# Will this change to a Trainium2 kernel pass its check?

The kernel runs 3 model parts in a row (lintf, moonenc, read2) on the 8 cores of one Trainium2 chip. It is written with Tile and Bass and kept as a source tree under src/, which a build step joins into one file. The check builds it, runs it in the instruction-level simulator with the race detector on, and compares the outputs with a reference. The source before the change passes.

## The change

~~~diff
--- a/src/common/arena.py
+++ b/src/common/arena.py
@@ -16,7 +16,7 @@
     "lintf.sums": (5, 6, 7, 5),
     "lintf.qkv": (2, 3), "lintf.heads": 5,
     "lintf.rows": 4,
-    "lintf.scores": 6, "lintf.state": 7,
+    "lintf.scores": (6, 2), "lintf.state": 7,
     "lintf.mix": (0, 1, 4),
     "lintf.project": (2, 3), "lintf.norm2": (0, 1),
     "lintf.up": (0, 1, 2, 3, 4, 5, 6, 7), "lintf.down": (0, 1, 2, 3),
--- a/src/lintf/attend.py
+++ b/src/lintf/attend.py
@@ -95,8 +95,8 @@
     scores.keep(k, t, 2)
     qkv.rows(k, t, 5)
     scores.keep(k, t, 3)
+    mix.divide(k, t, 0)
     scores.keep(k, t, 4)
-    mix.divide(k, t, 0)
     scores.keep(k, t, 5)
     mix.divide(k, t, 1)
     mix.divide(k, t, 2)
--- a/src/lintf/scores.py
+++ b/src/lintf/scores.py
@@ -1,18 +1,18 @@
 from src.common.arena import PSUM
 from src.common.core import Alu
-from src.lintf.config import HEAD
-BANK, STATE = PSUM["lintf.scores"], PSUM["lintf.state"]
+from src.lintf.config import HEAD, TILES
+BANKS, STATE = PSUM["lintf.scores"], PSUM["lintf.state"]
 PAIRS = 2
 def multiply(k, t, i):
     nc, odd = k.nc, i % 2
     nc.tensor.wait_ge(k.val_a, i + 1)
     if i == 0:
         nc.tensor.wait_ge(k.e0, 1)
-    nc.tensor.wait_ge(k.score_d, i)
+    nc.tensor.wait_ge(k.score_d, i if i < TILES - 1 else 0)
     for h in range(2):
         for n, j in enumerate(range(i - odd, i + 1)):
             at = 128 * ((1 + odd) * h + n)
-            put = nc.tensor.matmul(k.banks[BANK][:, at:at + 128], t.qkT[:, 2, 128 * j:128 * j + 128], t.qkT[:, h, 128 * i:128 * i + 128],
+            put = nc.tensor.matmul(k.banks[BANKS[i // (TILES - 1)]][:, at:at + 128], t.qkT[:, 2, 128 * j:128 * j + 128], t.qkT[:, h, 128 * i:128 * i + 128],
                                    start=True, stop=True)
     put.then_inc(k.score, 1)
     if i < 2 * PAIRS:
@@ -32,7 +32,7 @@
 def keep(k, t, i):
     width = 128 * (1 + i % 2)
     k.nc.vector.wait_ge(k.score, i + 1)
-    src = k.banks[BANK][:, :2 * width].rearrange("p (h t) -> p h t", h=2)
+    src = k.banks[BANKS[i // (TILES - 1)]][:, :2 * width].rearrange("p (h t) -> p h t", h=2)
     mask = k.const.mask[:, 256 - width:].unsqueeze(1).to_broadcast([128, 2, width])
     k.nc.vector.tensor_tensor(t.sT[:, i, :, :width], src, mask, op=Alu.mult).then_inc(k.score_d, 1)
 
--- a/src/schedule.py
+++ b/src/schedule.py
@@ -23,7 +23,7 @@
     fold.selectors(k, lt)
     own.prepare(k)
     out, up, down = lintf_plan.later_loads(lt, ins)
-    weights.run("load_lintf", [lintf_plan.own_loads(lt, ins, k.nc.sync.partition_id()), out, up, constants.late_loads(k.const, ins), moonenc_plan.angle_loads(mt, ins), moonenc_plan.qkvo_loads(mt, ins, 0)])
+    weights.run("load_lintf", [lintf_plan.own_loads(lt, ins, k.nc.sync.partition_id()), out, up, constants.late_loads(k.const, ins), moonenc_plan.angle_loads(mt, ins)])
     lintf.attend_and_share(k, lt)
     constants.turn_late(k)
     lintf.project_and_share(k, lt)
@@ -33,25 +33,25 @@
     (up0, dn0), (up1, dn1) = (moonenc_plan.mlp_loads(mt, ins, l) for l in range(2))
     weights.run("load_table0", [tables[:2]], pace=1)
     table.run(k, rt, 0)
-    weights.run("load_down", [down, tables[6:8], tables[10:11]], pace=2)
+    weights.run("load_down", [down, moonenc_plan.qkvo_loads(mt, ins, 0), tables[10:11]], pace=2)
     lintf.expand_and_share(k, lt, 8)
     lintf.finish(k, lt, 4, lintf.rest(k, lt, 0, 4, 0))
-    weights.run("load_moon0", [up0], pace=3)
+    weights.run("load_table3", [tables[6:8], tables[8:9]], pace=3)
     moonenc.enter_and_share(k, mt, 0, lt.y0[0], lintf.rest(k, lt, 0, 0, 4, mt.x))
     table.run(k, rt, 3)
-    weights.run("load_table4", [tables[8:10], dn0], pace=4)
+    weights.run("load_table4", [tables[9:10], up0], pace=4)
     moonenc.attend_and_share(k, mt, 0, 4)
     y0 = lintf.keep_rows(k, lt, 0)
     table.run(k, rt, 4)
     moonenc.finish(k, mt, 0, lintf.rest(k, lt, 4, 4, 0))
-    weights.run("load_moon1", [moonenc_plan.qkvo_loads(mt, ins, 1), tables[4:6], tables[11:], dn1], pace=5)
+    weights.run("load_moon1", [dn0, moonenc_plan.qkvo_loads(mt, ins, 1), tables[4:6], tables[11:]], pace=5)
     moonenc.enter_and_share(k, mt, 1, mt.x, lintf.rest(k, lt, 8, 4, 1))
     table.run(k, rt, 2)
     moonenc.attend_and_share(k, mt, 1, 4, lambda: lintf.share_rest(k, lt))
     weights.run("load_up1", [up1], pace=6)
     read2.clear(k, rt)
     table.run(k, rt, 5)
-    weights.run("load_table1", [read2_plan.mlp_loads(rt, ins), tables[2:3]], pace=7)
+    weights.run("load_table1", [dn1, read2_plan.mlp_loads(rt, ins), tables[2:3]], pace=7)
     moonenc.finish(k, mt, 1, read2.fold(k, rt, lintf.totals(k, lt)))
     y0 = lintf.keep_rows(k, lt, 1, y0)
     read2.enter_and_share(k, rt, mt)
~~~

## Review

No result has been printed yet. The change moves the last index of lintf.scores to PSUM bank 2 and reorders weight loads in src/schedule.py. What stands in src/lintf/attend.py from line 80 to its end, where the change swaps keep 4 and divide 0?

~~~text
$ cat -n src/lintf/attend.py | sed -n '80,118p'
80	    fold.weights(k, t, 2)
81	    norm1.stats(k, t, 0)
82	    norm1.stats(k, t, 1)
83	    fold.low_parts(k, t)
84	    norm1.stats(k, t, 2)
85	    norm1.stats(k, t, 3)
86	    qkv.rows(k, t, 0)
87	    norm1.stats(k, t, 4)
88	    qkv.rows(k, t, 1)
89	    norm1.stats(k, t, 5)
90	    qkv.rows(k, t, 2)
91	    qkv.rows(k, t, 3)
92	    scores.keep(k, t, 0)
93	    qkv.rows(k, t, 4)
94	    scores.keep(k, t, 1)
95	    scores.keep(k, t, 2)
96	    qkv.rows(k, t, 5)
97	    scores.keep(k, t, 3)
98	    scores.keep(k, t, 4)
99	    mix.divide(k, t, 0)
100	    scores.keep(k, t, 5)
101	    mix.divide(k, t, 1)
102	    mix.divide(k, t, 2)
103	def pool(k, t):
104	    k.nc.gpsimd.memset(t.va[:, :, :, HEAD:], 1.0).then_inc(k.e0, 1)
105	    for i in range(6):
106	        norm1.parts(k, t, i)
107	def finish(k, t, done):
108	    c, n = k.const, k.norm
109	    counts(done, (k.stat, 6), (k.rsq, 30), (k.scaled, 6), (k.shift, 6), (k.e0, 1), (k.mm_a, 3), (k.top, 6), (k.val, 6), (k.val_a, 6), (k.score, 6), (k.e3, 4),
110	           (k.pv_a, 2), (k.score_d, 6), (k.low, 6))
111	    done[(k.flip, 9)] = [*t.x, t.mix, c.ident]
112	    done[(k.mm, 6)] = [t.xT, t.w_g, t.rows, t.pairs]
113	    done[(k.e1, 3)] = [t.g_row, t.b_row, t.b_qkv, t.b6, t.sel, c.ones, *t.w]
114	    done[(k.e2, 4)] = [t.g_cols, t.high, t.low]
115	    done[(k.exp, 6)] = [t.e, t.one]
116	    done[(k.pv, 3)] = [t.sT, t.va, t.qk, t.qkT, t.state, t.six, c.mask]
117	    done[(k.pv_d, 3)] = [n.st, n.mv, n.root, n.power, n.shift]
118	    done[(k.flip_a, 9)] = [t.mixT, *k.banks]
~~~

The vector engine runs keep 3, keep 4, divide 0, keep 5 on lines 97 to 100. How do multiply, keep and keep_state wait and which bank does each touch?

~~~text
$ cat -n src/lintf/scores.py | sed -n '1,37p'
1	from src.common.arena import PSUM
2	from src.common.core import Alu
3	from src.lintf.config import HEAD
4	BANK, STATE = PSUM["lintf.scores"], PSUM["lintf.state"]
5	PAIRS = 2
6	def multiply(k, t, i):
7	    nc, odd = k.nc, i % 2
8	    nc.tensor.wait_ge(k.val_a, i + 1)
9	    if i == 0:
10	        nc.tensor.wait_ge(k.e0, 1)
11	    nc.tensor.wait_ge(k.score_d, i)
12	    for h in range(2):
13	        for n, j in enumerate(range(i - odd, i + 1)):
14	            at = 128 * ((1 + odd) * h + n)
15	            put = nc.tensor.matmul(k.banks[BANK][:, at:at + 128], t.qkT[:, 2, 128 * j:128 * j + 128], t.qkT[:, h, 128 * i:128 * i + 128],
16	                                   start=True, stop=True)
17	    put.then_inc(k.score, 1)
18	    if i < 2 * PAIRS:
19	        for h in range(2):
20	            add(k, t, i, h)
21	def add(k, t, i, h):
22	    if i == 2:
23	        k.nc.tensor.wait_ge(k.pv_a, 1)
24	    rows = slice(HEAD * h, HEAD * h + HEAD)
25	    put = k.nc.tensor.matmul(k.banks[STATE][rows, :HEAD + 1], t.qk[:, i % 3, 256 + HEAD * h:256 + HEAD * h + HEAD], t.va[:, i, h, :],
26	                             start=i % 2 == 0, stop=i % 2 == 1)
27	    if h == 1:
28	        put.then_inc(k.e3, 1)
29	def keep_state(k, t, p):
30	    k.nc.scalar.wait_ge(k.e3, 2 * p + 2)
31	    k.nc.scalar.copy(t.state[:, p, :], k.banks[STATE][:, :HEAD + 1]).then_inc(k.pv_a, 1)
32	def keep(k, t, i):
33	    width = 128 * (1 + i % 2)
34	    k.nc.vector.wait_ge(k.score, i + 1)
35	    src = k.banks[BANK][:, :2 * width].rearrange("p (h t) -> p h t", h=2)
36	    mask = k.const.mask[:, 256 - width:].unsqueeze(1).to_broadcast([128, 2, width])
37	    k.nc.vector.tensor_tensor(t.sT[:, i, :, :width], src, mask, op=Alu.mult).then_inc(k.score_d, 1)
~~~

The vector order of src/lintf/attend.py places qkv.rows among the score keeps. Which banks does src/lintf/qkv.py use, in particular bank 2 that the change gives to score index 5, and on what do its steps wait?

~~~text
$ cat -n src/lintf/qkv.py | sed -n '1,48p'
1	from src.common.arena import PSUM
2	from src.common import flips
3	from src.common.core import Act, Alu
4	from src.lintf.config import HEAD, KT
5	BANKS, HEADS = PSUM["lintf.qkv"], PSUM["lintf.heads"]
6	def project(k, t, i):
7	    k.nc.tensor.wait_ge(k.flip_a, i + 1)
8	    if i >= 2:
9	        k.nc.tensor.wait_ge(k.top, i - 1)
10	    for n in range(KT):
11	        k.nc.tensor.matmul(k.banks[BANKS[i % 2]][:, :384], t.xT[:, n, 128 * i:128 * i + 128], t.w_g[:, n].rearrange("p j c -> p (j c)"),
12	                           start=n == 0, stop=False)
13	def complete(k, t, i):
14	    if i == 0:
15	        k.nc.tensor.wait_ge(k.e2, 4)
16	    k.nc.tensor.wait_ge(k.shift, i + 1)
17	    k.nc.tensor.matmul(k.banks[BANKS[i % 2]][:, :384], t.rows[:, i, :], t.pairs[:], start=False, stop=True).then_inc(k.mm, 1)
18	def low(k, t, i):
19	    k.nc.scalar.wait_ge(k.mm, i + 1)
20	    k.nc.scalar.wait_ge(k.rsq, 5 * i + 5)
21	    k.nc.scalar.activation(t.e[:, i % 3, :], k.banks[BANKS[i % 2]][:, :256], Act.Relu, bias=t.one[:], scale=k.norm.shift[:, i:i + 1]).then_inc(k.low, 1)
22	def exp(k, t, i):
23	    e = t.e[:, i % 3, :]
24	    k.nc.scalar.wait_ge(k.low, i + 1)
25	    k.nc.scalar.activation(e, e, Act.Exp, scale=-1.0).then_inc(k.exp, 1)
26	def rows(k, t, i):
27	    nc, ps, root = k.nc, k.banks[BANKS[i % 2]], k.norm.root[:, i:i + 1]
28	    nc.vector.wait_ge(k.exp, i + 1)
29	    if i >= 3:
30	        nc.vector.wait_ge(k.val, i - 2)
31	        nc.vector.wait_ge(k.e3, i - 2)
32	    e = t.e[:, i % 3, :].rearrange("p (j h e) -> p j h e", j=2, h=2)
33	    z = ps[:, :256].rearrange("p (j h e) -> p j h e", j=2, h=2)
34	    for j, dst in enumerate(heads_of(t, i)):
35	        nc.vector.scalar_tensor_tensor(dst, z[:, j], root, e[:, j], op0=Alu.mult, op1=Alu.max)
36	    src = ps[:, 256:384].rearrange("p (h e) -> p h e", h=2)
37	    nc.vector.tensor_scalar(t.va[:, i, :, :HEAD], src, root, None, op0=Alu.mult).then_inc(k.top, 1)
38	def heads_of(t, i):
39	    blocks = t.qk[:, i % 3, :]
40	    return blocks[:, :384].rearrange("p (h e) -> p h e", h=2)[:, :, :HEAD], blocks[:, 256:].rearrange("p (h e) -> p h e", h=2)
41	def flip(k, t, i):
42	    k.nc.tensor.wait_ge(k.top, i + 1)
43	    k.nc.tensor.wait_ge(k.val_a, i)
44	    flips.flip(k, HEADS, [t.qk[:, i % 3, 128 * j:128 * j + 128] for j in range(3)], 128).then_inc(k.val, 1)
45	def keep(k, t, i):
46	    k.nc.scalar.wait_ge(k.val, i + 1)
47	    src = k.half(HEADS)[:, :384].rearrange("p (j t) -> p j t", j=3)
48	    flips.copy_out(k.nc.scalar, t.qkT[:, :, 128 * i:128 * i + 128], src).then_inc(k.val_a, 1)
~~~

The printed lines of src/lintf/attend.py do not cover the loads. In what order does src/schedule.py issue the weight loads and the compute that reads them?

~~~text
$ cat -n src/schedule.py | sed -n '1,65p'
1	from src.common import constants, core, norms, own, stream
2	from src.lintf import fold
3	from src.lintf import layer as lintf
4	from src.lintf import plan as lintf_plan
5	from src.moonenc import layer as moonenc
6	from src.moonenc import plan as moonenc_plan
7	from src.read2 import layer as read2
8	from src.read2 import plan as read2_plan
9	from src.read2 import table
10	def run(tc, ins, outs):
11	    k = core.Core(tc)
12	    k.const, k.norm, k.own = constants.place(k), norms.place(k), own.place(k)
13	    lt, mt, rt = lintf_plan.place(k), moonenc_plan.place(k), read2_plan.place(k)
14	    with tc.manual_schedule():
15	        program(k, lt, mt, rt, ins, outs)
16	    k.close()
17	def program(k, lt, mt, rt, ins, outs):
18	    weights = stream.Stream(k)
19	    tables = read2_plan.table_loads(rt, ins)
20	    weights.run("load_first", lintf_plan.first_loads(lt, ins), queues=lintf_plan.FIRST_QUEUES)
21	    norms.prepare(k)
22	    constants.prepare(k)
23	    fold.selectors(k, lt)
24	    own.prepare(k)
25	    out, up, down = lintf_plan.later_loads(lt, ins)
26	    weights.run("load_lintf", [lintf_plan.own_loads(lt, ins, k.nc.sync.partition_id()), out, up, constants.late_loads(k.const, ins), moonenc_plan.angle_loads(mt, ins), moonenc_plan.qkvo_loads(mt, ins, 0)])
27	    lintf.attend_and_share(k, lt)
28	    constants.turn_late(k)
29	    lintf.project_and_share(k, lt)
30	    lintf.fold_up(k, lt)
31	    moonenc.heads(k, mt)
32	    moonenc.tables(k, mt)
33	    (up0, dn0), (up1, dn1) = (moonenc_plan.mlp_loads(mt, ins, l) for l in range(2))
34	    weights.run("load_table0", [tables[:2]], pace=1)
35	    table.run(k, rt, 0)
36	    weights.run("load_down", [down, tables[6:8], tables[10:11]], pace=2)
37	    lintf.expand_and_share(k, lt, 8)
38	    lintf.finish(k, lt, 4, lintf.rest(k, lt, 0, 4, 0))
39	    weights.run("load_moon0", [up0], pace=3)
40	    moonenc.enter_and_share(k, mt, 0, lt.y0[0], lintf.rest(k, lt, 0, 0, 4, mt.x))
41	    table.run(k, rt, 3)
42	    weights.run("load_table4", [tables[8:10], dn0], pace=4)
43	    moonenc.attend_and_share(k, mt, 0, 4)
44	    y0 = lintf.keep_rows(k, lt, 0)
45	    table.run(k, rt, 4)
46	    moonenc.finish(k, mt, 0, lintf.rest(k, lt, 4, 4, 0))
47	    weights.run("load_moon1", [moonenc_plan.qkvo_loads(mt, ins, 1), tables[4:6], tables[11:], dn1], pace=5)
48	    moonenc.enter_and_share(k, mt, 1, mt.x, lintf.rest(k, lt, 8, 4, 1))
49	    table.run(k, rt, 2)
50	    moonenc.attend_and_share(k, mt, 1, 4, lambda: lintf.share_rest(k, lt))
51	    weights.run("load_up1", [up1], pace=6)
52	    read2.clear(k, rt)
53	    table.run(k, rt, 5)
54	    weights.run("load_table1", [read2_plan.mlp_loads(rt, ins), tables[2:3]], pace=7)
55	    moonenc.finish(k, mt, 1, read2.fold(k, rt, lintf.totals(k, lt)))
56	    y0 = lintf.keep_rows(k, lt, 1, y0)
57	    read2.enter_and_share(k, rt, mt)
58	    read2.gate_and_share(k, rt, 6)
59	    weights.run("load_table1b", [tables[3:4]], pace=8)
60	    table.run(k, rt, 1, range(4))
61	    read2.sum_and_share(k, rt)
62	    table.run(k, rt, 1, range(4, 8))
63	    halves = [(y0[:, 512 * c:512 * c + 512], outs[0][:, 512 * c:512 * c + 512]) for c in range(2)]
64	    read2.read_and_share(k, rt, halves, (mt.y1[:], outs[1]), 8)
65	    read2.finish(k, rt, outs[2], 12)
~~~

The change moves qkvo_loads of layer 0 to load_down, up0 to load_table4, dn0 to load_moon1 and dn1 to load_table1. Where does src/moonenc/plan.py place those tiles?

~~~text
$ cat -n src/moonenc/plan.py | sed -n '1,57p'
1	from src.common.core import BF, F32
2	from src.moonenc.config import KP
3	def place(k):
4	    rows = [(f"w_{n}{l}", "moon", 3328 * j, (KP, 4, 416), BF) for j, n in enumerate("qkv") for l in range(2)]
5	    rows += [(f"w_o{l}", "moon", 9984, (52, 8, 416), BF) for l in range(2)]
6	    for l in range(2):
7	        at = 16640 + 24960 * l
8	        rows += [
9	            (f"w_up{l}", "moon", at, (KP + 1, 4, 1664), BF),
10	            (f"w_dn{l}", "moon", at + 13312, (128, 13, 416), BF),
11	            (f"b_dn{l}", "moon", at + 24128, (1, 416), BF),
12	        ]
13	    return k.arena.place_all("moon", rows + [
14	        ("pT", "live", 0, (128, 4608), BF),
15	        ("turn", "flip", 46400, (96, 4, 8, 16, 2), F32),
16	        ("out", "live", 4096, (52, 8, 3, 96), BF),
17	        ("vB", "flip", 46400, (52, 768), BF),
18	        ("gT", "live", 0, (128, 13, 96), BF),
19	        ("got", "live", 17952, (128, 8, 3, 96), BF),
20	        ("kB", "flip", 51200, (128, 768), BF),
21	        ("qB", "flip", 52736, (128, 768), BF),
22	        ("V", "flip", 54304, (128, 6, 53), BF),
23	        ("mix", "flip", 50496, (128, 6, 52), BF),
24	        ("mixT", "live", 9856, (52, 8, 96), BF),
25	        ("hd_k", "mail", 832, (96, 8, 52), BF),
26	        ("hd_q", "mail", 1664, (96, 8, 52), BF),
27	        ("mixA", "live", 11392, (52, 8, 96), BF),
28	        ("h", "live", 12928, (96, 416), BF),
29	        ("hT", "live", 24896, (128, 4, 96), BF),
30	        ("x", "live", 22848, (96, 416), F32),
31	        ("nm", "live", 24512, (128, 6), BF),
32	        ("inv", "live", 24544, (128, 6), F32),
33	        ("tab", "live", 24576, (96, 2, 16, 2), F32),
34	        ("raw", "live", 22848, (128, 6, 2, 16), BF),
35	        ("y1", "live", 12928, (96, 416), BF),
36	    ])
37	def weight(t, name, l):
38	    return getattr(t, f"{name}{l}")
39	def qkvo_loads(t, ins, l):
40	    out = []
41	    for n in "kqv":
42	        w = weight(t, f"w_{n}", l)
43	        out.append((w, w[:], ins[f"moonenc_w_{n}"][l].rearrange("(p k) n -> p k n", p=KP)))
44	    w = weight(t, "w_o", l)
45	    return out + [(w, w[:], ins["moonenc_w_o"][l].rearrange("(h e) n -> e h n", h=8))]
46	def mlp_loads(t, ins, l):
47	    up, dn, bd = (weight(t, n, l) for n in ("w_up", "w_dn", "b_dn"))
48	    src, parts = ins["moonenc_w_up"][l].rearrange("(p k) n -> p k n", p=KP), [slice(416 * c, 416 * c + 416) for c in range(4)]
49	    return [
50	        *((up, up[:KP, :, cols], src[:, :, cols]) for cols in parts),
51	        (up, up[KP:, 3, :], ins["moonenc_b_up"][l].rearrange("(o n) -> o n", o=1)),
52	    ], [
53	        (dn, dn[:], ins["moonenc_w_down"][l].rearrange("(k p) n -> p k n", p=128)),
54	        (bd, bd[:], ins["moonenc_b_down"][l].rearrange("(o n) -> o n", o=1)),
55	    ]
56	def angle_loads(t, ins):
57	    return [(t.raw, t.raw[:, :, j, :], ins[n].rearrange("(i p) n -> p i n", p=128)) for j, n in enumerate(("moonenc_cos", "moonenc_sin"))]
~~~

moonenc/plan.py lines 52 to 54 show that dn0 is the loads of w_dn0 and b_dn0; the change issues dn0 in load_moon1, which stands after moonenc.finish of layer 0 on lines 46 and 47 of schedule.py. What does finish in src/moonenc/layer.py compute?

~~~text
$ cat -n src/moonenc/layer.py | sed -n '1,27p'
1	from src.common import exchange
2	from src.moonenc import attend, enter, prepare, tail
3	from src.moonenc.config import HEAD
4	def tables(k, t):
5	    prepare.tables(k, t)
6	def heads(k, t):
7	    prepare.heads(k, t)
8	def enter_and_share(k, t, l, rows, beside=None):
9	    with exchange.open_(k, 1, t.got) as cc:
10	        enter.run(k, t, l, rows, beside)
11	        gain = exchange.scatter(cc, 0, t.got[:HEAD], t.out[:], "R e S n t -> S e R n t")
12	        exchange.arrived(cc, 0, gain, t.got)
13	def attend_and_share(k, t, l, idle, between=None):
14	    if between:
15	        attend.run(k, t, l, idle)
16	        between()
17	        with exchange.open_(k, 1, t.mixA) as cc:
18	            share(k, t, cc)
19	        return
20	    with exchange.open_(k, 1, t.mixA) as cc:
21	        attend.run(k, t, l, idle)
22	        share(k, t, cc)
23	def share(k, t, cc):
24	    gain = exchange.scatter(cc, 0, t.mixA[:], t.mixT[:], "R e S t -> S e R t")
25	    exchange.arrived(cc, 0, gain, t.mixA)
26	def finish(k, t, l, beside):
27	    tail.run(k, t, l, beside)
~~~

In moonenc/plan.py line 10 places w_dn0 and line 11 b_dn0, and line 37 hands tiles out through weight. Which lines in src read w_dn and b_dn, so that the stage reading dn0 can be fixed in program order?

~~~text
$ grep -rnE 'w_dn|b_dn|w_up|plan\.weight|weight\(' src
src/main.py:9:        "read2_w_gate": cols, "read2_w_up": cols, "read2_w_down": rows,
src/moonenc/tail.py:15:        done[(k.mm, 2)] = [weight(t, "w_o", l), t.mixA]
src/moonenc/tail.py:18:        done[(k.mm, 5)] = [weight(t, "w_up", l)]
src/moonenc/tail.py:21:        done[(k.mm, 7)] = [weight(t, "w_dn", l), weight(t, "b_dn", l), t.gT, c.ones]
src/moonenc/mlp.py:9:    w, (first, last) = weight(t, "w_up", l), GROUPS[g]
src/moonenc/mlp.py:29:    w = weight(t, "w_dn", l)
src/moonenc/mlp.py:32:        product(k, out, [row_of_ones(k, OWN, weight(t, "b_dn", l)[:, cols])], last=False)
src/moonenc/plan.py:9:            (f"w_up{l}", "moon", at, (KP + 1, 4, 1664), BF),
src/moonenc/plan.py:10:            (f"w_dn{l}", "moon", at + 13312, (128, 13, 416), BF),
src/moonenc/plan.py:11:            (f"b_dn{l}", "moon", at + 24128, (1, 416), BF),
src/moonenc/plan.py:37:def weight(t, name, l):
src/moonenc/plan.py:42:        w = weight(t, f"w_{n}", l)
src/moonenc/plan.py:44:    w = weight(t, "w_o", l)
src/moonenc/plan.py:47:    up, dn, bd = (weight(t, n, l) for n in ("w_up", "w_dn", "b_dn"))
src/moonenc/plan.py:48:    src, parts = ins["moonenc_w_up"][l].rearrange("(p k) n -> p k n", p=KP), [slice(416 * c, 416 * c + 416) for c in range(4)]
src/moonenc/enter.py:10:    w = weight(t, ("w_k", "w_q")[n], l)
src/moonenc/enter.py:14:    w = weight(t, "w_v", l)
src/moonenc/enter.py:75:        done[(k.mm, 2)] = [weight(t, "w_k", l), weight(t, "w_q", l)]
src/moonenc/enter.py:76:        done[(k.val, 2)] = [weight(t, "w_v", l)]
src/moonenc/outproj.py:9:    w = weight(t, "w_o", l)
src/read2/gate.py:48:        put = product(k, out, [(t.w_dn[:, m, 128 * kk:128 * kk + 128], t.hidT[:, m, :]) for m in range(2)])
src/read2/gate.py:70:        done[(k.pv, 2)] = [t.w_dn, t.hidT]
src/read2/plan.py:15:        ("w_dn", "moon", 20480, (96, 2, 640), BF),
src/read2/plan.py:50:    for j, n in enumerate(("w_gate", "w_up")):
src/read2/plan.py:55:    return out + [(t.w_dn, t.w_dn[:, :, :576], src), (t.w_dn, t.w_dn[:, :, 576:], src[:, :, 512:])]
src/lintf/mlp.py:10:        put = k.nc.tensor.matmul(out, t.w_up[:, 4 * turn + kk, m * 128:m * 128 + 128], t.h2A[turn][:, 4 * c:4 * c + 4, kk, :],
src/lintf/mlp.py:24:    steps = [(t.hidT[:, kk, i, :], t.w_dn[:, kk, :FIRST]) for kk in range(4)]
src/lintf/mlp.py:52:        done[(k.pv_d, 3)] += [*t.h2A, t.w_up, t.b_up, t.hidT, t.w_dn, k.const.ident, *b]
src/lintf/plan.py:21:        ("w_up", "flip", 24576, (128, 8, 512), BF),
src/lintf/plan.py:23:        ("w_dn", "flip", 16384, (128, 4, 1024), BF),
src/lintf/plan.py:61:    for w, n, order, parts in ((t.w_o, "w_o", "(k p)", 4), (t.w_up, "w_mup", "(p k)", 2), (t.w_dn, "w_mdown", "(k p)", 2)):
src/lintf/rest.py:18:            product(k, bank, [(t.hidT[:, kk, i, :], t.w_dn[:, kk, cols]) for kk in range(4)]).then_inc(k.e2, 1)
src/lintf/rest.py:33:        done[(k.e3, self.count)] = [t.hidT, t.w_dn, *(t.yq[i] for i in sorted(tiles)), *(k.banks[b] for b in BANKS)]
src/lintf/fold.py:63:        steps = [(t.w_up[:, n, 128 * m:128 * m + 128], c.late[:, 8 + n:9 + n]) for n in range(KT)]
src/lintf/fold.py:69:        put = flips.gain_out(nc.vector, t.w_up[:, n, :], t.w_up[:, n, :], gain[:, n:n + 1])
src/lintf/fold.py:73:    done[(k.e0, 1)] = [t.w_up, c.late_f, c.late, k.banks[MLP]]
~~~

The program order of schedule.py puts moonenc.finish of layer 0 ahead of load_moon1. How does src/moonenc/mlp.py use the down weights?

~~~text
$ cat -n src/moonenc/mlp.py | sed -n '1,39p'
1	from src.common.arena import PSUM
2	from src.common.core import Act
3	from src.common.products import product, row_of_ones
4	from src.moonenc import norm, outproj
5	from src.moonenc.config import GROUPS, HALVES, KP, KT, OWN
6	from src.moonenc.plan import weight
7	BANKS = PSUM["moon.down"]
8	def up(k, t, l, g):
9	    w, (first, last) = weight(t, "w_up", l), GROUPS[g]
10	    for m in range(first, last):
11	        rows = [KP] * (KT - 1) + [KP + 1]
12	        steps = [(w[:rows[kk], kk, 128 * m:128 * m + 128], t.hT[:rows[kk], kk, :]) for kk in range(KT)]
13	        put = product(k, k.banks[PSUM["moon.up"][g]][:, OWN * (m - first):OWN * (m - first + 1)], steps)
14	    put.then_inc(k.mm, 1)
15	def gelu(k, t, g):
16	    first, last = GROUPS[g]
17	    k.nc.scalar.wait_ge(k.mm, 3 + g)
18	    k.nc.scalar.activation(t.gT[:, first:last, :].rearrange("p m t -> p (m t)"), k.banks[PSUM["moon.up"][g]][:, :OWN * (last - first)],
19	                           Act.Gelu_apprx_tanh).then_inc(k.mm_a, 1)
20	def run(k, t, l, beside):
21	    nc = k.nc
22	    norm.run(k, t, t.x[:], "moonenc_g_m", l, 0, 0, 0, 0, beside)
23	    norm.ready(k, 0, 0)
24	    nc.scalar.preload_act_table(Act.Gelu_apprx_tanh)
25	    for g in range(3):
26	        up(k, t, l, g)
27	        gelu(k, t, g)
28	    nc.scalar.preload_act_table(Act.Exp if l == 0 else Act.Silu)
29	    w = weight(t, "w_dn", l)
30	    for h, cols in enumerate(HALVES):
31	        out = outproj.out(k, BANKS, h)
32	        product(k, out, [row_of_ones(k, OWN, weight(t, "b_dn", l)[:, cols])], last=False)
33	        for g, (first, last) in enumerate(GROUPS):
34	            nc.tensor.wait_ge(k.mm_a, g + 1)
35	            put = product(k, out, [(t.gT[:, m, :], w[:, m, cols]) for m in range(first, last)], first=False, last=g == 2)
36	        put.then_inc(k.mm, 1)
37	        if l == 0:
38	            nc.vector.wait_ge(k.mm, 6 + h)
39	            outproj.add(k, t, BANKS, h)
~~~

mlp.run reads w_dn0 through lines 29 to 35 of src/moonenc/mlp.py. Open hazards: dn0 loads after its reader; the score bank. In what order does src/moonenc/tail.py run outproj and mlp in one critical section?

~~~text
$ cat -n src/moonenc/tail.py | sed -n '1,25p'
1	from src.common import norms
2	from src.common.core import counts, touch, whole
3	from src.moonenc import mlp, outproj
4	from src.moonenc.plan import weight
5	def run(k, t, l, beside):
6	    done, c, b = {}, k.const, k.banks
7	    with k.tc.tile_critical(name=f"moon_tail{l}", done=done):
8	        touch(k.nc.vector, t.x, t.h, t.hT)
9	        touch(k.nc.scalar, t.hT, t.gT)
10	        touch(k.nc.gpsimd, k.norm.root)
11	        outproj.run(k, t, l)
12	        mlp.run(k, t, l, beside)
13	        norms.finish(k, done, 1, t.h)
14	        counts(done, (k.flip_a, 1))
15	        done[(k.mm, 2)] = [weight(t, "w_o", l), t.mixA]
16	        done[(k.flip, 2)] = [c.ident]
17	        done[(k.flip_d, 1)] = [b[5], c.late_f]
18	        done[(k.mm, 5)] = [weight(t, "w_up", l)]
19	        done[(k.mm_a, 2)] = [b[2]]
20	        done[(k.mm_a, 3)] = [t.hT, b[7]]
21	        done[(k.mm, 7)] = [weight(t, "w_dn", l), weight(t, "b_dn", l), t.gT, c.ones]
22	        done[(k.mm_d, 4 - 2 * l)] = [t.x, k.norm.st]
23	        done[(k.mm_d, 4) if l == 0 else (k.mm, 7)] += [b[4], b[6]]
24	        beside.end(done)
25	        whole(done)
~~~

tail.py puts outproj.run on line 11 before mlp.run on line 12 in one section whose done names w_dn on line 21. The answer turns on what the libraries and the simulator do with an SBUF read that no earlier write covers. Which lines in lib/concourse speak of uninitialized or unwritten memory, or of a tile read before a write?

~~~text
$ grep -rnE '[Uu]ninit|[Uu]nwritten|never written|before (any|it is|being) writ|not been written|not initialized' lib/concourse
(library or docs, not printed)
~~~

bass_interp_rust.pyi lines 453 to 465 say unwritten reads raise by default. For dn0 no later load can serve finish 0. What does lib/concourse/bass_interp_rust.pyi say of the unwritten-read check around lines 445 to 470?

~~~text
$ cat -n lib/concourse/bass_interp_rust.pyi | sed -n '445,472p'
(library or docs, not printed)
~~~

The bank index in the changed scores.py is i // (TILES - 1), and the placed tiles could overlap w_dn0 at moon offset 29952. What is TILES in the config, and which lines in src place tiles in the moon region outside the plan already read?

~~~text
$ grep -rnE '^TILES|TILES.*=|"moon", [0-9]|place_all|arena\.place\(' src
src/common/arena.py:50:    def place_all(self, prefix, rows):
src/common/constants.py:14:    return k.arena.place_all("const", [
src/common/own.py:3:TILES, PART, OWN = 6, 16, 96
src/common/own.py:5:    return k.arena.place("own", "flip", 45056, (128, TILES * (OWN + PART)), BF)
src/common/norms.py:3:    return k.arena.place_all("norm", [
src/moonenc/config.py:8:TOKENS, TILES, HALF = 768, 6, 384
src/moonenc/weigh.py:15:    src = k.half(V_BANK)[:, :HEAD * TILES].rearrange("p (j e) -> p j e", j=TILES)
src/moonenc/plan.py:4:    rows = [(f"w_{n}{l}", "moon", 3328 * j, (KP, 4, 416), BF) for j, n in enumerate("qkv") for l in range(2)]
src/moonenc/plan.py:5:    rows += [(f"w_o{l}", "moon", 9984, (52, 8, 416), BF) for l in range(2)]
src/moonenc/plan.py:13:    return k.arena.place_all("moon", rows + [
src/moonenc/attend.py:50:    done[(k.score, TILES)] = [t.got]
src/moonenc/attend.py:51:    done[(k.score_d, TILES)] = [b[2]]
src/moonenc/attend.py:52:    done[(k.low, TILES)] = [t.nm]
src/read2/plan.py:4:    t = k.arena.place_all("read", [
src/read2/plan.py:8:        ("P", "moon", 0, (128, 3, 512), BF),
src/read2/plan.py:9:        ("PT", "moon", 3072, (128, 3, 4, 128), BF),
src/read2/plan.py:10:        ("acc", "moon", 6144, (128, 576), F32),
src/read2/plan.py:13:        ("diag", "moon", 9600, (128, 8, 128), BF),
src/read2/plan.py:14:        ("w_gu", "moon", 16640, (128, 5, 2, 192), BF),
src/read2/plan.py:15:        ("w_dn", "moon", 20480, (96, 2, 640), BF),
src/read2/plan.py:16:        ("x2", "moon", 23040, (16, 640), BF),
src/read2/plan.py:17:        ("sg", "moon", 24320, (128, 192), F32),
src/read2/plan.py:18:        ("hid", "moon", 25088, (128, 192), BF),
src/read2/plan.py:19:        ("hidT", "moon", 25472, (96, 2, 128), BF),
src/read2/plan.py:22:        ("root", "moon", 27424, (16, 1), F32), ("rK", "moon", 27456, (128, 1), F32),
src/read2/plan.py:23:        ("sq", "moon", 28704, (128, 5, 128), BF),
src/read2/plan.py:24:        ("xK", "moon", 29984, (128, 5, 128), BF),
src/read2/plan.py:26:        ("yA", "moon", 31264, (128, 8, 5, 16), BF),
src/read2/plan.py:29:        ("hf", "moon", 34304, (128, 6, 128), BF),
src/read2/plan.py:30:        ("mx", "moon", 35840, (128, GROUPS), F32),
src/read2/plan.py:31:        ("sums", "moon", 35904, (128, GROUPS), F32),
src/read2/plan.py:32:        ("neg", "moon", 35968, (128, 4), F32),
src/read2/plan.py:33:        ("alpha", "moon", 36000, (128, 4), F32),
src/read2/plan.py:34:        ("wt", "moon", 36128, (128, 8), F32),
src/read2/plan.py:35:        ("all", "moon", 36160, (128, 8), F32),
src/read2/plan.py:36:        ("tiny", "moon", 36192, (128, 4), F32),
src/read2/plan.py:37:        ("ms", "moon", 36224, (128, 1), F32),
src/read2/plan.py:38:        ("rstd", "moon", 36256, (128, 1), F32),
src/read2/plan.py:42:        ("res0", "moon", 0, (128, 288), BF), ("res1", "moon", 576, (128, 288), BF),
src/lintf/config.py:4:TILES = 6
(45 lines in all)
~~~

The last grep gave TILES = 6 on line 4 of src/lintf/config.py and the read2 tiles placed in the moon region; it does not show when they are written. Does the check on the changed kernel report an unwritten read of w_dn0 or b_dn0 in moon_tail0?

## Verdict

1. Score bank: with TILES = 6, index 5 moves to bank 2 and loses its score_d wait. Bank 2 last held qkv index 4. scores.py line 8 waits val_a 6, which follows qkv.keep 5, flip 5 and rows 5; rows 4 stands earlier on the vector engine and low 4 precedes exp 4 and rows 4. Closed.
2. qkvo of layer 0 and up0 still precede their readers in schedule.py. dn1 now waits pace 7 in load_table1, ahead of finish 1. Whether later pace counts and aliases hold was not worked through fully: open, of lower weight.
3. dn0 moves from load_table4 (line 42) to load_moon1 (line 47), behind moonenc.finish 0 (line 46).
4. tail.py line 12 runs mlp.run, which reads b_dn0 and w_dn0 (mlp.py lines 29 to 35).
5. No writer of w_dn0 stands earlier, and the stub says that an unwritten read raises by default. This weighs most: bad read.

Forecast: bad read.

## The check

~~~text
tile_stack_lintf_moonenc_read2.py: 48 modules, 2148 lines
E   concourse.bass_interp.WorkerFailure: Worker process crashed during simulation: 1 (exit code 1), 2 (exit code 1), 3 (exit code 1), 4 (exit code 1), 5 (exit code 1), 6 (exit code 1), 7 (exit code 1), 8 (exit code 1)
E   Worker 1 raised RuntimeError: Attempt to read data for sbuf tensor timed_kernel/moon_b_dn0_190 (id: 103) accessed memory that's uninitialized [len(self.mem_ids) = 186]
E   caused by RuntimeError: in instruction I-2142: OpDebugInfo(OpDebugInfoData { op_name: None, tensorizer_id: None, filename: Some("tile_stack_lintf_moonenc_read2.py"), lineno: Some(259), bass_funcname: Some("common_products__product"), kernel_name: Some("test_tile_stack_lintf_moonenc_read2:timed_kernel"), 
E   (The other workers' errors are in this exception's `raised`, and on stderr.)
1 failed
~~~

## Finding the cause

The output answers the question: the run stopped on an uninitialized read of moon_b_dn0 in common_products__product, so b_dn0 is the first of the dn0 tiles to be caught. In the changed src/schedule.py, which load sections between lines 33 and 56 stand ahead of moonenc.finish of layer 0, and what does each hold?

~~~text
$ cat -n src/schedule.py | sed -n '33,60p'
33	    (up0, dn0), (up1, dn1) = (moonenc_plan.mlp_loads(mt, ins, l) for l in range(2))
34	    weights.run("load_table0", [tables[:2]], pace=1)
35	    table.run(k, rt, 0)
36	    weights.run("load_down", [down, moonenc_plan.qkvo_loads(mt, ins, 0), tables[10:11]], pace=2)
37	    lintf.expand_and_share(k, lt, 8)
38	    lintf.finish(k, lt, 4, lintf.rest(k, lt, 0, 4, 0))
39	    weights.run("load_table3", [tables[6:8], tables[8:9]], pace=3)
40	    moonenc.enter_and_share(k, mt, 0, lt.y0[0], lintf.rest(k, lt, 0, 0, 4, mt.x))
41	    table.run(k, rt, 3)
42	    weights.run("load_table4", [tables[9:10], up0], pace=4)
43	    moonenc.attend_and_share(k, mt, 0, 4)
44	    y0 = lintf.keep_rows(k, lt, 0)
45	    table.run(k, rt, 4)
46	    moonenc.finish(k, mt, 0, lintf.rest(k, lt, 4, 4, 0))
47	    weights.run("load_moon1", [dn0, moonenc_plan.qkvo_loads(mt, ins, 1), tables[4:6], tables[11:]], pace=5)
48	    moonenc.enter_and_share(k, mt, 1, mt.x, lintf.rest(k, lt, 8, 4, 1))
49	    table.run(k, rt, 2)
50	    moonenc.attend_and_share(k, mt, 1, 4, lambda: lintf.share_rest(k, lt))
51	    weights.run("load_up1", [up1], pace=6)
52	    read2.clear(k, rt)
53	    table.run(k, rt, 5)
54	    weights.run("load_table1", [dn1, read2_plan.mlp_loads(rt, ins), tables[2:3]], pace=7)
55	    moonenc.finish(k, mt, 1, read2.fold(k, rt, lintf.totals(k, lt)))
56	    y0 = lintf.keep_rows(k, lt, 1, y0)
57	    read2.enter_and_share(k, rt, mt)
58	    read2.gate_and_share(k, rt, 6)
59	    weights.run("load_table1b", [tables[3:4]], pace=8)
60	    table.run(k, rt, 1, range(4))
~~~

The output names tensor moon_b_dn0 and source line 259 of the joined file. Does check.log name any other tensor or instruction in the errors of workers 2 to 8?

~~~text
$ grep -rnE 'uninitialized|Worker [0-9] raised|potentially conflicting' check.log
33:RuntimeError: Attempt to read data for sbuf tensor timed_kernel/moon_b_dn0_190 (id: 103) accessed memory that's uninitialized [len(self.mem_ids) = 186]
51:RuntimeError: Attempt to read data for sbuf tensor timed_kernel/moon_b_dn0_190 (id: 103) accessed memory that's uninitialized [len(self.mem_ids) = 186]
69:RuntimeError: Attempt to read data for sbuf tensor timed_kernel/moon_b_dn0_190 (id: 103) accessed memory that's uninitialized [len(self.mem_ids) = 186]
87:RuntimeError: Attempt to read data for sbuf tensor timed_kernel/moon_b_dn0_190 (id: 103) accessed memory that's uninitialized [len(self.mem_ids) = 186]
105:RuntimeError: Attempt to read data for sbuf tensor timed_kernel/moon_b_dn0_190 (id: 103) accessed memory that's uninitialized [len(self.mem_ids) = 186]
123:RuntimeError: Attempt to read data for sbuf tensor timed_kernel/moon_b_dn0_190 (id: 103) accessed memory that's uninitialized [len(self.mem_ids) = 186]
141:RuntimeError: Attempt to read data for sbuf tensor timed_kernel/moon_b_dn0_190 (id: 103) accessed memory that's uninitialized [len(self.mem_ids) = 186]
159:RuntimeError: Attempt to read data for sbuf tensor timed_kernel/moon_b_dn0_190 (id: 103) accessed memory that's uninitialized [len(self.mem_ids) = 186]
174:E   Worker 1 raised RuntimeError: Attempt to read data for sbuf tensor timed_kernel/moon_b_dn0_190 (id: 103) accessed memory that's uninitialized [len(self.mem_ids) = 186]
~~~

check.log lines 33 to 159 show the same tensor, moon_b_dn0, in each printed error, and lines 34 to 45 of schedule.py hold no load of dn0. Does the kernel pass once dn0 is issued in load_table4, ahead of moonenc.finish of layer 0, with the other moves kept?

The message names moon_b_dn0, read uninitialized in product, which mlp.py line 32 of moonenc calls in section moon_tail0. tail.run is entered from moonenc.finish, line 46 of src/schedule.py. The change took dn0, the loads of w_dn0 and b_dn0, out of load_table4 (line 42) and put it first in load_moon1 (line 47). The section on line 46 has no earlier write of b_dn0 to wait for, and the load is written behind the read. The tensor engine therefore reads bytes that no load has filled. dn1 does not share the fault: load_table1, line 54, stands ahead of its reader on line 55.

~~~diff
--- a/src/schedule.py
+++ b/src/schedule.py
@@ -39,12 +39,12 @@
     weights.run("load_table3", [tables[6:8], tables[8:9]], pace=3)
     moonenc.enter_and_share(k, mt, 0, lt.y0[0], lintf.rest(k, lt, 0, 0, 4, mt.x))
     table.run(k, rt, 3)
-    weights.run("load_table4", [tables[9:10], up0], pace=4)
+    weights.run("load_table4", [tables[9:10], up0, dn0], pace=4)
     moonenc.attend_and_share(k, mt, 0, 4)
     y0 = lintf.keep_rows(k, lt, 0)
     table.run(k, rt, 4)
     moonenc.finish(k, mt, 0, lintf.rest(k, lt, 4, 4, 0))
-    weights.run("load_moon1", [dn0, moonenc_plan.qkvo_loads(mt, ins, 1), tables[4:6], tables[11:]], pace=5)
+    weights.run("load_moon1", [moonenc_plan.qkvo_loads(mt, ins, 1), tables[4:6], tables[11:]], pace=5)
     moonenc.enter_and_share(k, mt, 1, mt.x, lintf.rest(k, lt, 8, 4, 1))
     table.run(k, rt, 2)
     moonenc.attend_and_share(k, mt, 1, 4, lambda: lintf.share_rest(k, lt))
~~~

The kernel will likely pass: dn0 will be written in load_table4 ahead of moon_tail0, whose read then waits for that load, and the score bank, the divide order and the other moved loads will likely raise no further message.

~~~text
tile_stack_lintf_moonenc_read2.py: 48 modules, 2148 lines
Relative error of output 0 in the simulator: 2.978e-03
Relative error of output 1 in the simulator: 3.476e-03
Relative error of output 2 in the simulator: 9.876e-03
1 passed
~~~

The fix was run again with one part left out at a time (lines of the changed kernel):
- src/schedule.py:42: needed; without it: E   concourse.bass_interp.WorkerFailure: Worker process crashed during simulation: 1 (exit code 1), 2 (exit code 1), 3 (exit code 1), 4 (exit code 1), 5 (exit code 1), 6 (exit code 1), 7 (exit code 1)
- src/schedule.py:47: not needed, the check passes without it.

What is left of the fix, which passes:

~~~diff
--- a/src/schedule.py
+++ b/src/schedule.py
@@ -39,7 +39,7 @@
     weights.run("load_table3", [tables[6:8], tables[8:9]], pace=3)
     moonenc.enter_and_share(k, mt, 0, lt.y0[0], lintf.rest(k, lt, 0, 0, 4, mt.x))
     table.run(k, rt, 3)
-    weights.run("load_table4", [tables[9:10], up0], pace=4)
+    weights.run("load_table4", [tables[9:10], up0, dn0], pace=4)
     moonenc.attend_and_share(k, mt, 0, 4)
     y0 = lintf.keep_rows(k, lt, 0)
     table.run(k, rt, 4)
~~~

## Why

The change takes dn0, the loads of w_dn0 and b_dn0, out of load_table4 and issues it in load_moon1 on line 47 of src/schedule.py, behind moonenc.finish of layer 0 on line 46. That call runs section moon_tail0, where src/moonenc/mlp.py hands b_dn0 to product on line 32 and w_dn0 on line 35. The first run stopped on an uninitialized read of moon_b_dn0. With dn0 added to load_table4 the check passed, even with the load in load_moon1 kept. The printed errors name b_dn0, so the runs do not isolate whether w_dn0 alone would fail.

In these runs, the order with its only dn0 load written behind moonenc.finish of layer 0 failed, while those with a dn0 load in load_table4, ahead of that call, held.

Read before the verdict: src/lintf/attend.py:80-118, src/lintf/scores.py:1-37, src/lintf/qkv.py:1-48, src/schedule.py:1-65, src/moonenc/plan.py:1-57, src/moonenc/layer.py:1-27, src/moonenc/mlp.py:1-39, src/moonenc/tail.py:1-25, lib/concourse/bass_interp_rust.pyi:445-472.
